# Will this change to a Trainium2 kernel pass its check?

The kernel runs 4 model parts in a row (aimv2, gmlpb, mamba370, rnnt) on the 8 cores of one Trainium2 chip. It is written with Tile and Bass and kept as a source tree under src/, which a build step joins into one file. The check builds it, runs it in the instruction-level simulator with the race detector on, and compares the outputs with a reference. The source before the change passes.

## The change

~~~diff
--- a/src/aimv2/attend.py
+++ b/src/aimv2/attend.py
@@ -54,9 +54,9 @@
             last = nc.tensor.transpose(ps[:, 128 * t:128 * t + 128], k["mixn"][:, t, :], k["ident"][:])
         self.mix_free = k.pe(last)
         k.pe.hold(nc.vector, self.mix_free)
-        for blk, lo, cols, core, cores, off, w in CLASSES:
+        for blk, lo, cols, name, core, cores, off, w in CLASSES:
             if blk == b:
-                out, cells = k["send1"][:, core:core + cores, off:off + w], ps[:, lo:lo + cols]
+                out, cells = k[name][:, core:core + cores, off:off + w], ps[:, lo:lo + cols]
                 if w == A:
                     out, cells = out.rearrange("p c (i j) -> p c i j", i=STEPS), cells.rearrange("p (i c j) -> p c i j", i=STEPS, c=CORES)
                 else:
--- a/src/aimv2/attention.py
+++ b/src/aimv2/attention.py
@@ -42,9 +42,9 @@
             feed.take(PIECES[i])
         norm.run(between)
         own = own_rows(k, k.io[XT + 4])
-        k.pool.hold(nc.sync, k.pool(nc.gpsimd.memset(k["h0"][:], 0.0)))
+        k.pool.hold(nc.gpsimd, k.pool(nc.gpsimd.memset(k["h0"][:], 0.0)))
         rows = vectors.load(k, k.io[XT + 5])
-        k.stream.issue("gu5")
+        k.stream.issue("up4")
         feed.add(project(k, 0, 2, norm, k.bank[2], scaled[0]), project(k, 1, 2, norm, k.bank[3], scaled[1]))
         feed.drain()
         k.act.hold(nc.tensor)
@@ -58,7 +58,7 @@
         k.act.hold(nc.tensor)
         k.pe.hold(nc.gpsimd)
         permute(k)
-        k.stream.issue("down01")
+        k.stream.issue("down00")
         attend.weights(0, 0)
         for b in range(3):
             for g in range(3):
@@ -67,11 +67,12 @@
                 elif b < 2:
                     attend.weights(b + 1, 0)
                 if g == 0 and b:
-                    attend.place(b - 1)
+                    placed = attend.place(b - 1)
                 attend.products(b, g, lambda r: scores.step(1 + r % 2, b + 1))
             attend.normalize(b)
         end = attend.place(2)
-        finished(k, "send1", (k.dve, end))
+        finished(k, "send1a", (k.dve, placed))
+        finished(k, "send1b", (k.dve, end))
         finished(k, list(vectors.PLAN), (k.io[XT + 5], rows))
         finished(k, ["xo_0", "xo_1", "gm_0", "gm_1"], (k.io[XT + 4], own))
 
--- a/src/aimv2/config.py
+++ b/src/aimv2/config.py
@@ -6,7 +6,8 @@
 BLOCKS = [(0, 512), (512, 512), (1024, 256)]
 VTILES = [(0, 4), (4, 4), (8, 2)]
 GROUPS = [(0, 4), (4, 4), (8, 2)]
-CLASSES = [(0, 0, 480, 0, 8, 0, A), (0, 480, 32, 0, 8, A, B), (1, 0, 256, 0, 8, AB, C), (1, 256, 256, 0, 4, ABC, D), (2, 0, 256, 4, 4, ABC, D)]
+CLASSES = [(0, 0, 480, "send1a", 0, 8, 0, A), (0, 480, 32, "send1a", 0, 8, A, B), (1, 0, 256, "send1a", 0, 8, AB, C),
+           (1, 256, 256, "send1b", 0, 4, 0, D), (2, 0, 256, "send1b", 4, 4, 0, D)]
 GROUP_TOKENS = [(0, ABC), (ABC, D)]
 HID_GROUPS = [(0, 3), (3, 3), (6, 3), (9, 3), (12, 3), (15, 3), (18, 3), (21, 1)]
 
--- a/src/aimv2/dense.py
+++ b/src/aimv2/dense.py
@@ -2,25 +2,36 @@
 from src.aimv2.gate_up import gate_up
 from src.aimv2.project import norm, project
 from src.common.dims import ACT, GELU, LN_EXP, SILU
+from src.common.feed import warm
 from src.common.section import finished, section
 from src.gmlpb import dense_in
 from src.gmlpb.loads import constants
+from src.gmlpb.position import Turn
 from src.mamba370 import weights
-ISSUE = {1: "win0", 2: "down11", 3: "wout0", 5: "wzv", 6: "mwo00", 7: "mwo01"}
+ISSUE = {1: "win2", 2: "down10", 3: "down12", 5: "wout1", 6: "wpg", 7: "mwo00"}
 def dense(k):
     nc = k.nc
     with section(k, "aimv2_dense"):
         rows = constants(k, k.io[0])
         ready = k.act(nc.scalar.activation(k["hf"][:, 1:2], k["hdt"][:, 1:2], ACT.Exp))
         added, c = project(k)
-        k.stream.issue("win1")
+        k.stream.issue("down02")
+        turn = Turn(k)
+        turn.tiles(k.bank[4:6])
         ready = norm(k, added, c)
         nc.scalar.preload_act_table_set(SILU)
+        for _ in range(2):
+            copied = turn.copy(nc.scalar, k.act)
         ready = gate_up(k, ready, lambda g: k.stream.issue(ISSUE[g]) if g in ISSUE else None)
         nc.scalar.preload_act_table_set(LN_EXP)
+        copied[0].hold(nc.tensor, copied[1])
         ready = down_first(k, 0, k.bank[4], ready)
+        turn.tiles([k.bank[5], k.bank[7]])
+        warm(k, k.bank[3], 6)
         ready = dense_in.norm_in(k, ready, [k.bank[6]])
         nc.scalar.preload_act_table_set(GELU)
+        for _ in range(2):
+            copied = turn.copy(nc.scalar, k.act)
         k.io[0].hold(nc.tensor, rows)
         k.io[0].hold(nc.vector, rows)
         done = dense_in.second_half(k, ready, k.bank[0:3])
@@ -29,11 +40,17 @@
         ready = dense_in.rstd_second(k, c)
         send = dense_in.scale_second(k, ready)
         finished(k, "gvn", (k.dve, send))
-        finished(k, ["bank0", "bank1", "bank2"], (k.act, done[2]), (k.pe, k.pe.n))
         nc.scalar.preload_act_table_set(GELU)
         banks = [k.bank[b] for b in (3, 6, 7, 5)]
+        copied[0].hold(nc.tensor, copied[1])
         counts = dense_in.first_half(k, banks)
+        k.act.hold(nc.tensor, done[2])
+        turn.tiles(k.bank[0:3] + [k.bank[4]])
         dense_in.gelu_first(k, counts, banks)
-        weights.fold(k)
-        down_first(k, 1, k.bank[4])
+        for _ in range(4):
+            turned = turn.copy(nc.vector, k.dve)
+        finished(k, "wposT", turned, (k.act, copied[1]))
+        finished(k, ["bank0", "bank1", "bank2"], turned, (k.pe, k.pe.n))
+        weights.halves(k)
+        weights.fold(k, 0)
 
--- a/src/aimv2/loads.py
+++ b/src/aimv2/loads.py
@@ -19,14 +19,14 @@
     lane.dma(k.nc.sync.dma_start(out=k["wqkv"][:, :, i, :], in_=k.ins[f"aimv2_w_{'qkv'[i]}"].rearrange("(k p) n -> p k n", p=128)))
 def own_rows(k, lane):
     nc, x, g = k.nc, k.ins["aimv2_x"], k.ins["aimv2_g_m"]
-    pid = nc.sync.partition_id()
+    pid = nc.gpsimd.partition_id()
     abc, d = k["xo_0"], k["xo_1"]
-    lane.dma(nc.sync.dma_start(out=abc[0:A, :], in_=x[0:480, :].rearrange("(i r) f -> i r f", i=10)[:, bass.ds(pid * 6, 6), :]))
+    lane.dma(nc.gpsimd.dma_start(out=abc[0:A, :], in_=x[0:480, :].rearrange("(i r) f -> i r f", i=10)[:, bass.ds(pid * 6, 6), :]))
     for out, lo, hi, n in ((abc[A:AB, :], 480, 512, B), (abc[AB:ABC, :], 512, 768, C)):
-        lane.dma(nc.sync.dma_start(out=out, in_=x[lo:hi, :][bass.ds(pid * n, n), :]))
+        lane.dma(nc.gpsimd.dma_start(out=out, in_=x[lo:hi, :][bass.ds(pid * n, n), :]))
     for n in range(2):
-        lane.dma(nc.sync.dma_start(out=d[D * n:D * n + D, :], in_=x[768:1280, 512 * n:512 * n + 512][bass.ds(pid * D, D), :]))
-        lane.dma(nc.sync.dma_start(out=k["gm_1"][D * n:D * n + D, :], in_=g[512 * n:512 * n + 512].partition_broadcast(D)))
-    lane.dma(nc.sync.dma_start(out=k["gm_0"][:], in_=g.partition_broadcast(ABC)))
+        lane.dma(nc.gpsimd.dma_start(out=d[D * n:D * n + D, :], in_=x[768:1280, 512 * n:512 * n + 512][bass.ds(pid * D, D), :]))
+        lane.dma(nc.gpsimd.dma_start(out=k["gm_1"][D * n:D * n + D, :], in_=g[512 * n:512 * n + 512].partition_broadcast(D)))
+    lane.dma(nc.gpsimd.dma_start(out=k["gm_0"][:], in_=g.partition_broadcast(ABC)))
     return lane.n
 
--- a/src/aimv2/plan.py
+++ b/src/aimv2/plan.py
@@ -1,7 +1,7 @@
 from src.aimv2.config import DIM, T
 from src.common.arena import RECV
 from src.common.arena import WORK as W
-from src.common.dims import ABC, BF16, F32, OWN
+from src.common.dims import ABC, BF16, D, F32, OWN
 XT, XN, PT = 5, 4, 8
 PLAN = {
     "hT": (W, [128, 8, T], BF16),
@@ -21,11 +21,13 @@
     "nmb0": (W + 48128, [128, 512], BF16),
     "nmb1": (W + 49152, [128, 512], BF16),
     "mixn": (W + 50176, [128, 4, 128], BF16),
-    "send1": (W + 51200, [128, 8, OWN], BF16),
+    "send1a": (W + 51200, [128, 8, ABC], BF16),
+    "send1b": (W + 52736, [128, 8, D], BF16),
     "mx": (W + 53760, [128, 10, 4], F32),
     "nm": (W + 53920, [128, 10], F32),
     "rinv": (W + 53984, [128, 12], F32),
-    "recv1": (RECV, [128, 8, OWN], BF16),
+    "recv1a": (RECV, [128, 8, ABC], BF16),
+    "recv1b": (RECV + 1536, [128, 8, D], BF16),
     "x1_0": (W, [ABC, DIM], F32),
     "x1_1": (W + 4096, [128, 512], F32),
     "h2_0": (W + 6144, [ABC, DIM], BF16),
--- a/src/aimv2/project.py
+++ b/src/aimv2/project.py
@@ -2,19 +2,19 @@
 from src.common.flips import flip, flip_out
 from src.common.norms import rstd
 def project(k):
-    nc, pe, dve, recv = k.nc, k.pe, k.dve, k["recv1"]
+    nc, pe, dve = k.nc, k.pe, k.dve
     x0, x1 = k["x1_0"], k["x1_1"]
     out = []
     for n in range(2):
         for h in range(8):
             k.stream.ready(nc.tensor, f"wo{h // 4}")
-            last = nc.tensor.matmul(k.bank[n][0:ABC, :], recv[:, h, 0:ABC], k[f"wo{h // 4}"][:, h % 4, 512 * n:512 * n + 512], start=h == 0, stop=h == 7)
+            last = nc.tensor.matmul(k.bank[n][0:ABC, :], k["recv1a"][:, h, :], k[f"wo{h // 4}"][:, h % 4, 512 * n:512 * n + 512], start=h == 0, stop=h == 7)
         pe.hold(nc.vector, pe(last))
         cols = slice(512 * n, 512 * n + 512)
         out.append(dve(nc.vector.tensor_tensor(x0[:, cols], k.bank[n][0:ABC, :], k["xo_0"][:, cols], ALU.add)))
     for h in range(8):
         for n in range(2):
-            last = nc.tensor.matmul(k.bank[2][D * n:D * n + D, :], recv[:, h, ABC:ABC + D], k[f"wo{h // 4}"][:, h % 4, 512 * n:512 * n + 512], start=h == 0, stop=h == 7)
+            last = nc.tensor.matmul(k.bank[2][D * n:D * n + D, :], k["recv1b"][:, h, :], k[f"wo{h // 4}"][:, h % 4, 512 * n:512 * n + 512], start=h == 0, stop=h == 7)
     c = pe(last)
     for j in range(2):
         k.stream.release(f"wo{j}", pe, c)
--- a/src/common/arena.py
+++ b/src/common/arena.py
@@ -7,7 +7,8 @@
 WORK = 22 * KB
 RING = 86 * KB
 SLOT = 8 * KB
-SLOTS = 15
+SLOTS = 14
+EXTRA = RING + SLOT * SLOTS
 class Arena:
     def __init__(self, nc):
         self.nc = nc
--- a/src/common/exchange.py
+++ b/src/common/exchange.py
@@ -1,6 +1,9 @@
-def send(kit, out, src, pattern, rearrange=False):
-    with kit.tc.collective(replica_groups=[list(range(8))], shared_outs=[out], sems=1) as cc:
-        how = {"rearrange": pattern} if rearrange else {"repeat": pattern}
-        inc = cc.remote_dma_broadcast_einops(out, src, remote_sem=cc.sems[0], **how)
-        cc.wait_inc(cc.sems[0], inc, acquire=[out])
+def send(k, *moves):
+    with k.tc.collective(replica_groups=[list(range(8))], shared_outs=[m[0] for m in moves], sems=len(moves)) as cc:
+        counts = []
+        for sem, (out, src, pattern) in zip(cc.sems, moves):
+            how = "rearrange" if "S" in pattern.split("->")[0] else "repeat"
+            counts.append(cc.remote_dma_broadcast_einops(out, src, remote_sem=sem, **{how: pattern}))
+        for sem, count, (out, _, _) in zip(cc.sems, counts, moves):
+            cc.wait_inc(sem, count, acquire=[out])
 
--- a/src/common/outputs.py
+++ b/src/common/outputs.py
@@ -1,13 +1,12 @@
 from src.common import exchange
-from src.common.dims import A, AB, ABC, BF16, CORES, D, STEPS, rows_a
-def gather(k, name, src, shape):
-    g = k.nc.dram_tensor(name, [CORES, *shape], BF16)
-    exchange.send(k, g[:], src, "R p f -> S R p f")
-    return g
-def store(k, out, g, width, rows):
+from src.common.dims import A, AB, ABC, BF16, CORES, D, SEQ
+def gather(k, *sources):
+    out = [k.nc.dram_tensor(name, [CORES, *t.shape], BF16) for name, t in sources]
+    exchange.send(k, *[(g[:], t, "R p f -> S R p f") for g, (_, t) in zip(out, sources)])
+    return out
+def store(k, out, g, rows):
     start = k.nc.sync.dma_start
-    for c in range(CORES):
-        start(out=rows_a(out, width)[c], in_=g[c, 0:A, :].rearrange("(i j) f -> i j f", i=STEPS))
+    start(out=out[0:480, :].rearrange("(i c j) f -> c i (j f)", c=CORES, j=SEQ), in_=g[:, 0:A, :].rearrange("c (i j) f -> c i (j f)", j=SEQ))
     if rows >= AB:
         start(out=out[480:512, :].rearrange("(c r) f -> c r f", c=8), in_=g[:, A:AB, :])
     if rows >= ABC:
--- a/src/common/vectors.py
+++ b/src/common/vectors.py
@@ -13,12 +13,13 @@
     "hdt": (CONST + 4320, [4, 8], BF16),
     "hf": (CONST + 4352, [4, 8], F32),
     "h0": (CONST + 4384, [128, 128], BF16),
+    "ghalf": (CONST + 4640, [128, 4], F32),
 }
 def column(k, name, n):
     return k["cols"][:, FIRST[name]:FIRST[name] + n]
 def load(k, lane):
     nc, ins, rows = k.nc, k.ins, k["rows"]
-    start, pid = nc.sync.dma_start, nc.sync.partition_id()
+    start, pid = nc.gpsimd.dma_start, nc.gpsimd.partition_id()
     for name, lo in FIRST.items():
         if name != "taps":
             src = ins[name].rearrange("(k p) -> k p", p=128)
--- a/src/gmlpb/dense_out.py
+++ b/src/gmlpb/dense_out.py
@@ -1,6 +1,8 @@
+from src.aimv2.down import down_rest
 from src.common.dims import ABC, ALU
 from src.common.section import finished, section
 from src.mamba370.own import norm_in
+from src.mamba370.weights import tap_diagonals
 def dense_out(k):
     nc, pe, dve = k.nc, k.pe, k.dve
     with section(k, "gmlpb_out"):
@@ -16,9 +18,10 @@
         c = pe(nc.tensor.matmul(k.bank[5][0:ABC, :], k["ones"][row, 0:ABC], k["brow"][row, 0:512], start=False, stop=True))
         for h in range(2):
             k.stream.release(f"wout{h}", pe, c)
-        k.stream.issue("rdn1")
         pe.hold(nc.vector, c)
         c = dve(nc.vector.tensor_tensor(y[:], k.bank[5][0:ABC, :], k["y0_0"][:, 0:512], ALU.add))
         finished(k, "y1", (dve, c))
         finished(k, "send4", (dve, norm_in(k, c, k.bank[6])))
+        down_rest(k, k.bank[4])
+        tap_diagonals(k)
 
--- a/src/gmlpb/plan.py
+++ b/src/gmlpb/plan.py
@@ -1,9 +1,10 @@
-from src.common.arena import RECV
+from src.common.arena import EXTRA, RECV
 from src.common.arena import WORK as W
 from src.common.dims import ABC, BF16, CORES, F32
 from src.gmlpb.config import DIM, HALF, T
+WPP = [W + 12352, W + 13888, W + 16640, W + 18176, *(EXTRA + 1536 * i for i in range(4))]
 PLAN = {
-    **{f"wpp{i}": (W + 1536 * i, [ABC, CORES, ABC], BF16) for i in range(8)},
+    **{f"wpp{i}": (WPP[i], [ABC, CORES, ABC], BF16) for i in range(8)},
     "y1": (W + 15552, [ABC, DIM], BF16),
     "wposT": (W + 20480, [ABC, CORES, T], BF16),
     "gs": (W + 41728, [ABC, HALF], BF16),
--- a/src/gmlpb/position.py
+++ b/src/gmlpb/position.py
@@ -1,5 +1,4 @@
 from src.common.dims import A, AB, ABC, BF16
-from src.common.lanes import Ring
 def permute(k):
     g = k.nc.gpsimd
     for t in range(8):
@@ -12,16 +11,21 @@
         if t % 4 == 3:
             k.stream.release(name, k.pool, c)
     return c
-def turn(k):
-    nc, ring = k.nc, Ring([k.bank[6], k.bank[7]])
-    for t in range(8):
-        bank = ring.take(nc.tensor)
-        ps = bank[:].bitcast(BF16)[0:ABC, 0:768].rearrange("p (c t) -> p c t", c=8)
-        for c in range(8):
-            last = nc.tensor.transpose(ps[:, c], k[f"wpp{t}"][:, c, :], k["ident"][0:ABC, 0:ABC])
-        count = k.pe(last)
-        engine, lane = (nc.vector, k.dve) if t % 2 else (nc.scalar, k.act)
+class Turn:
+    def __init__(self, k):
+        self.k, self.done, self.open = k, 0, []
+    def tiles(self, banks):
+        k = self.k
+        for bank in banks:
+            ps, t = bank[:].bitcast(BF16)[0:ABC, 0:768].rearrange("p (c t) -> p c t", c=8), self.done
+            for c in range(8):
+                last = k.nc.tensor.transpose(ps[:, c], k[f"wpp{t}"][:, c, :], k["ident"][0:ABC, 0:ABC])
+            self.open.append((t, ps, k.pe(last)))
+            self.done += 1
+    def copy(self, engine, lane):
+        k = self.k
+        t, ps, count = self.open.pop(0)
         k.pe.hold(engine, count)
-        copy = engine.tensor_copy if t % 2 else engine.copy
-        ring.give((lane, lane(copy(k["wposT"][:, :, ABC * t:ABC * t + ABC], ps))))
+        copy = engine.copy if engine is k.nc.scalar else engine.tensor_copy
+        return lane, lane(copy(k["wposT"][:, :, ABC * t:ABC * t + ABC], ps))
 
--- a/src/gmlpb/spatial.py
+++ b/src/gmlpb/spatial.py
@@ -1,8 +1,8 @@
-from src.aimv2.down import down_rest
+from src.aimv2.down import down_first
 from src.common.dims import ABC
 from src.common.section import finished, section
 from src.gmlpb.config import TILE
-from src.mamba370.weights import tap_diagonals
+from src.mamba370.weights import fold
 def spatial(k):
     nc, pe = k.nc, k.pe
     with section(k, "gmlpb_spatial"):
@@ -22,7 +22,7 @@
         finished(k, "send3", copied[2], copied[3])
         for b in range(4):
             finished(k, f"bank{b}", (pe, pe.n), copied[b])
-        tap_diagonals(k)
-        down_rest(k, k.bank[4])
-        k.stream.issue("rup1")
+        down_first(k, 1, k.bank[4])
+        fold(k, 1)
+        fold(k, 2)
 
--- a/src/mamba370/plan.py
+++ b/src/mamba370/plan.py
@@ -5,12 +5,11 @@
 PLAN = {
     "wf": (W + 6144, [128, 4, 772], BF16),
     "dtap": (W + 41728, [128, 16, 128], BF16),
-    "ghalf": (W + 46336, [128, 4], F32),
     "hn": (W + 16896, [AB, 512], BF16),
     "mjunk": (W + 17920, [AB, 512], BF16),
     "send4": (W + 18944, [128, 4, AB], BF16),
     "mstats": (W + 64896, [128, 8], F32),
-    "recv4": (RECV + 8704, [128, 4, CORES, AB], BF16),
+    "recv4": (RECV + 8704, [128, CORES, 4, AB], BF16),
     "mhT": (W + 20480, [128, 4, T], BF16),
     "pre": (W + 24576, [128, 4, 516], BF16),
     "u": (W + 28704, [128, 4, T], BF16),
--- a/src/mamba370/project.py
+++ b/src/mamba370/project.py
@@ -7,8 +7,8 @@
     ready = []
     for t, (engine, lane) in enumerate(((nc.vector, k.dve), (nc.scalar, k.act), (nc.vector, k.dve), (nc.gpsimd, k.pool))):
         copy = engine.copy if engine is nc.scalar else engine.tensor_copy
-        ready.append((lane, lane(copy(hT[:, t, 0:480].rearrange("p (i c j) -> p i c j", i=STEPS, c=CORES), recv[:, t, :, 0:A].rearrange("p c (i j) -> p i c j", i=STEPS)))))
-    ready.append((k.dve, k.dve(nc.vector.tensor_copy(hT[:, :, 480:512].rearrange("p k (c j) -> p k c j", c=CORES), recv[:, :, :, A:AB]))))
+        ready.append((lane, lane(copy(hT[:, t, 0:480].rearrange("p (i c j) -> p i c j", i=STEPS, c=CORES), recv[:, :, t, 0:A].rearrange("p c (i j) -> p i c j", i=STEPS)))))
+    ready.append((k.dve, k.dve(nc.vector.tensor_copy(hT[:, :, 480:512].rearrange("p k (c j) -> p k c j", c=CORES), recv[:, :, :, A:AB].rearrange("p c k j -> p k c j")))))
     return ready
 class Project:
     def __init__(self, k, banks, conv_banks):
--- a/src/mamba370/sequence.py
+++ b/src/mamba370/sequence.py
@@ -11,6 +11,8 @@
         for lane, c in in_order(k):
             lane.hold(nc.tensor, c)
         ran = steps(k, p, k.bank[0])
+        k.pe.hold(nc.sync)
+        k.stream.issue("rdn1")
         nc.scalar.preload_act_table_set(EXP)
         p.tile(2, nc.scalar, k.act)
         p.tile(3, nc.vector, k.dve)
--- a/src/mamba370/weights.py
+++ b/src/mamba370/weights.py
@@ -1,32 +1,24 @@
 from src.common.dims import ALU
 from src.common.vectors import column
-from src.mamba370.config import Z
-def fold(k):
-    nc, dve, wf, cols, taps = k.nc, k.dve, k["wf"], column(k, "mamba370_g_a", 8), column(k, "taps", 16)
-    k.stream.ready(nc.vector, "wzv", "wpg")
+def halves(k):
+    taps = column(k, "taps", 16)
+    k.dve(k.nc.vector.tensor_scalar(taps, taps, 0.5, None, ALU.mult))
+    k.dve(k.nc.vector.tensor_scalar(k["ghalf"][:], column(k, "mamba370_g_a", 8)[:, 4:8], 0.5, None, ALU.mult))
+def fold(k, part):
+    nc, dve, wf, cols = k.nc, k.dve, k["wf"], column(k, "mamba370_g_a", 8)
+    name, src, n = ("wpg", k["wpg"], 260) if part == 2 else ("wzv", k["wzv"][:, part], 256)
+    k.stream.ready(nc.vector, name)
+    lo, g, half = 256 * part, k["ghalf"][:] if part == 0 else cols[:, 4:8], (0.5, ALU.mult) if part == 0 else (None,)
+    for kt in range(4):
+        last = nc.vector.tensor_scalar(wf[:, kt, lo:lo + n], src[:, kt, 0:n], cols[:, kt:kt + 1], half[0], ALU.mult, *half[1:])
+    dve(last)
     dve.hold(nc.vector)
-    parts = ((0, k["wzv"][:, 0], 256), (256, k["wzv"][:, 1], 256), (512, k["wpg"], 260))
-    for lo, src, n in parts:
-        for kt in range(4):
-            if lo == Z:
-                last = nc.vector.tensor_scalar(wf[:, kt, lo:lo + n], src[:, kt, 0:n], cols[:, kt:kt + 1], 0.5, ALU.mult, ALU.mult)
-            else:
-                last = nc.vector.tensor_scalar(wf[:, kt, lo:lo + n], src[:, kt, 0:n], cols[:, kt:kt + 1], None, ALU.mult)
-    dve(last)
-    dve(nc.vector.tensor_scalar(taps, taps, 0.5, None, ALU.mult))
-    half = dve(nc.vector.tensor_scalar(k["ghalf"][:], cols[:, 4:8], 0.5, None, ALU.mult))
-    dve.hold(nc.vector, half)
-    for lo, src, n in parts:
-        g = k["ghalf"][:] if lo == Z else cols[:, 4:8]
-        for kt in range(4):
-            last = nc.vector.scalar_tensor_tensor(wf[:, kt, lo:lo + n], src[:, kt + 4, 0:n], g[:, kt:kt + 1], wf[:, kt, lo:lo + n], ALU.mult, ALU.add)
-    c = dve(last)
-    for name in ("wzv", "wpg"):
-        k.stream.release(name, dve, c)
+    for kt in range(4):
+        last = nc.vector.scalar_tensor_tensor(wf[:, kt, lo:lo + n], src[:, kt + 4, 0:n], g[:, kt:kt + 1], wf[:, kt, lo:lo + n], ALU.mult, ALU.add)
+    k.stream.release(name, dve, dve(last), last=part > 0)
 def tap_diagonals(k):
     nc = k.nc
-    k.dve.hold(nc.gpsimd)
     for j in range(16):
-        last = nc.gpsimd.tensor_scalar(k["dtap"][:, j, :], k["ident"][:], column(k, "taps", 16)[:, j:j + 1], None, ALU.mult)
-    k.pool(last)
+        last = nc.vector.tensor_scalar(k["dtap"][:, j, :], k["ident"][:], column(k, "taps", 16)[:, j:j + 1], None, ALU.mult)
+    k.dve(last)
 
--- a/src/schedule.py
+++ b/src/schedule.py
@@ -5,7 +5,6 @@
 from src.common.dims import A, AB, ABC
 from src.common.section import section
 from src.gmlpb import loads as gmlpb_loads
-from src.gmlpb import position
 from src.gmlpb.dense_out import dense_out
 from src.gmlpb.spatial import spatial
 from src.mamba370 import loads as mamba_loads
@@ -18,22 +17,25 @@
     outs = k.outs
     consts.build(k)
     attention(k)
-    exchange.send(k, k["recv1"][:], k["send1"][:], "R e S t -> S e R t", rearrange=True)
-    with section(k, "gmlpb_position"):
-        position.turn(k)
+    turn = "R e S t -> S e R t"
+    exchange.send(k, (k["recv1a"][:], k["send1a"][:], turn), (k["recv1b"][:], k["send1b"][:], turn))
+    with section(k, "vectors"):
         vectors.turn(k, k.bank[4:6])
     dense(k)
-    exchange.send(k, k["recv2"][:], k["gvn"][:].rearrange("p (s f) -> p s f", s=8), "R t S f -> S t R f", rearrange=True)
+    exchange.send(k, (k["recv2"][:], k["gvn"][:].rearrange("p (s f) -> p s f", s=8), "R t S f -> S t R f"))
     spatial(k)
-    exchange.send(k, k["recv3"][:], k["send3"][:], "R f S q t -> S f R q t", rearrange=True)
+    exchange.send(k, (k["recv3"][:], k["send3"][:], "R f S q t -> S f R q t"))
     dense_out(k)
-    exchange.send(k, k["recv4"][:], k["send4"][:], "R p q l -> S p q R l")
+    exchange.send(k, (k["recv4"][:], k["send4"][:], "R p q l -> S p R q l"))
     sequence(k)
-    exchange.send(k, k["recv5"][:], k["send5"][:], "R p S f l -> S p R f l", rearrange=True)
+    exchange.send(k, (k["recv5"][:], k["send5"][:], "R p S f l -> S p R f l"))
     last(k)
-    outputs.store(k, outs[0], outputs.gather(k, "y0_first", k["y0_0"][:], [ABC, 1024]), 1024, ABC)
-    outputs.store_last(k, outs[0], outputs.gather(k, "y0_last", k["y0_1"][:], [128, 512]))
-    outputs.store(k, outs[1], outputs.gather(k, "y1_all", k["y1"][:], [ABC, 512]), 512, ABC)
-    outputs.store(k, outs[2], outputs.gather(k, "y2_all", k["y2"][:], [AB, 1024]), 1024, AB)
-    outputs.store(k, outs[3], outputs.gather(k, "y3_all", k["y3"][:], [A, 512]), 512, A)
+    first, rest, y1 = outputs.gather(k, ("y0_first", k["y0_0"][:]), ("y0_rest", k["y0_1"][:]), ("y1_all", k["y1"][:]))
+    outputs.store(k, outs[0], first, ABC)
+    outputs.store_last(k, outs[0], rest)
+    outputs.store(k, outs[1], y1, ABC)
+    y2, = outputs.gather(k, ("y2_all", k["y2"][:]))
+    outputs.store(k, outs[2], y2, AB)
+    y3, = outputs.gather(k, ("y3_all", k["y3"][:]))
+    outputs.store(k, outs[3], y3, A)
 
~~~

## Review

The diff moves the loads of vectors.load and own_rows from nc.sync to nc.gpsimd, and adds tile ghalf at CONST + 4640 in src/common/vectors.py. Which lanes, holds and tiles does the whole of src/common/vectors.py set, and what do its turn and load read and write?

~~~text
$ cat -n src/common/vectors.py | sed -n '1,60p'
1	import concourse.bass as bass
2	from src.common.arena import CONST
3	from src.common.dims import BF16, F32
4	from src.common.flips import flip, flip_out
5	FIRST = {"gmlpb_g_a0": 0, "gmlpb_b_a0": 4, "mamba370_g_a": 8, "mamba370_g_o": 16, "taps": 32, "rnnt_g_m": 48, "rnnt_b_m": 52, "rnnt_b_mup": 56}
6	ROWS = 72
7	PLAN = {
8	    "rows": (CONST + 3488, [ROWS, 128], BF16),
9	    "cols": (CONST + 3744, [128, ROWS], F32),
10	    "urows": (CONST + 4032, [16, 96], BF16),
11	    "ucols": (CONST + 4224, [96, 16], F32),
12	    "skip": (CONST + 4288, [128, 2], BF16),
13	    "hdt": (CONST + 4320, [4, 8], BF16),
14	    "hf": (CONST + 4352, [4, 8], F32),
15	    "h0": (CONST + 4384, [128, 128], BF16),
16	}
17	def column(k, name, n):
18	    return k["cols"][:, FIRST[name]:FIRST[name] + n]
19	def load(k, lane):
20	    nc, ins, rows = k.nc, k.ins, k["rows"]
21	    start, pid = nc.sync.dma_start, nc.sync.partition_id()
22	    for name, lo in FIRST.items():
23	        if name != "taps":
24	            src = ins[name].rearrange("(k p) -> k p", p=128)
25	            lane.dma(start(out=rows[lo:lo + src.shape[0], :], in_=src))
26	    taps, lo = ins["mamba370_taps"], FIRST["taps"]
27	    for f in range(2):
28	        lane.dma(start(out=rows[lo + 4 * f:lo + 4 * f + 4, :], in_=taps[:, bass.ds(pid * 256 + 128 * f, 128)]))
29	        lane.dma(start(out=rows[lo + 8 + 4 * f:lo + 12 + 4 * f, :], in_=taps[:, 2048 + 128 * f:2176 + 128 * f]))
30	    lane.dma(start(out=k["urows"][:], in_=ins["gmlpb_b_in0"][0:1536].rearrange("(u p) -> u p", p=96)))
31	    for h in range(4):
32	        out = k["skip"][64 * (h % 2):64 * (h % 2) + 64, h // 2:h // 2 + 1]
33	        lane.dma(start(out=out, in_=ins["mamba370_skip"][h:h + 1].partition_broadcast(64), allow_slow_non_contiguous=True))
34	    for i, n in enumerate(("dt_bias", "a_log")):
35	        lane.dma(start(out=k["hdt"][:, i:i + 1], in_=ins[f"mamba370_{n}"].unsqueeze(1), allow_slow_non_contiguous=True))
36	    for g in range(4):
37	        lane.dma(start(out=k["h0"][32 * g:32 * g + 6, :], in_=ins["rnnt_h0"][:, 128 * g:128 * g + 128]))
38	    return lane.n
39	def turn(k, banks):
40	    view, c = flip(k, banks[0], k["rows"], ROWS, 1)
41	    flip_out(k, k["cols"][:].unsqueeze(1), view, c)
42	    view, c = flip(k, banks[1], k["urows"], 16, 1, 96)
43	    flip_out(k, k["ucols"][:].unsqueeze(1), view, c)
44	    k.dve(k.nc.vector.tensor_copy(k["hf"][:, 0:1], k["hdt"][:, 0:1]))
~~~

Lines 36-37 write h0 by DMA into partitions 32g to 32g+5, over the memset that attention issues on nc.gpsimd; the tiles are at CONST + 3488 to 4640, and turn reads rows, urows and hdt. The diff now holds nc.gpsimd on k.pool itself. Does hold in src/common/lanes.py (named by the import the diff removes) still make the queue wait when the engine is the lane's own?

~~~text
$ cat -n src/common/lanes.py | sed -n '1,80p'
1	class Lane:
2	    def __init__(self, tc, name):
3	        self.sem, self.n, self.seen = tc.alloc_semaphore(name), 0, {}
4	    def restart(self):
5	        self.n, self.seen = 0, {}
6	    def __call__(self, inst, by=1):
7	        inst.then_inc(self.sem, by)
8	        self.n += by
9	        return self.n
10	    def dma(self, inst):
11	        return self(inst, 16)
12	    def hold(self, engine, count=None):
13	        count = self.n if count is None else count
14	        if count > self.seen.get(engine.engine, 0):
15	            engine.wait_ge(self.sem, count)
16	            self.seen[engine.engine] = count
17	class Ring:
18	    def __init__(self, items):
19	        self.items, self.turn = list(items), -1
20	        self.credit = [None] * len(self.items)
21	    def restart(self):
22	        self.credit = [None] * len(self.items)
23	    def take(self, *engines):
24	        self.turn += 1
25	        credit = self.credit[self.turn % len(self.items)]
26	        for lane, count in credit or ():
27	            for engine in engines:
28	                lane.hold(engine, count)
29	        return self.items[self.turn % len(self.items)]
30	    def give(self, *credit, back=0):
31	        self.credit[(self.turn - back) % len(self.items)] = credit
~~~

The vectors.py lines give h0 and its neighbours but not their sizes against the arena. The diff also changes placements, the ring's slots and EXTRA. Which W, RECV, CONST or RING placements does the whole of src/ contain, and could ghalf, recv1b or wpp4 to wpp7 meet one of them?

~~~text
$ grep -rnE '\((W|RECV|CONST|RING|STATS)\b[^)]*, \[|KB|SLOT|W \+ ' src
src/aimv2/plan.py:7:    "hT": (W, [128, 8, T], BF16),
src/aimv2/plan.py:8:    "wqkv": (W + 20480, [128, 8, 3, 128], BF16),
src/aimv2/plan.py:9:    "qT": (W + 26624, [128, T], BF16),
src/aimv2/plan.py:10:    "kT": (W + 29184, [128, T], BF16),
src/aimv2/plan.py:11:    "v": (W + 31744, [128, 10, 132], BF16),
src/aimv2/plan.py:12:    "garows": (W + 34400, [8, 128], BF16),
src/aimv2/plan.py:13:    "ga": (W + 34400 + 256, [128, 8], F32),
src/aimv2/plan.py:14:    "stats1": (W + 34688, [128, 2, 16], F32),
src/aimv2/plan.py:15:    "junk0": (W + 34816, [128, DIM], BF16),
src/aimv2/plan.py:16:    "junk1": (W + 36864, [128, DIM], BF16),
src/aimv2/plan.py:17:    **{f"xn{i}": (W + 38912 + 2048 * i, [128, DIM], BF16) for i in range(XN)},
src/aimv2/plan.py:18:    **{f"xt{i}": (W + 47104 + 2048 * i, [128, DIM], BF16) for i in range(XT)},
src/aimv2/plan.py:19:    **{f"pT{i}": (W + 38912 + 1024 * i, [128, 512], BF16) for i in range(PT)},
src/aimv2/plan.py:20:    "diag": (W + 47104, [128, 4, 128], BF16),
src/aimv2/plan.py:21:    "nmb0": (W + 48128, [128, 512], BF16),
src/aimv2/plan.py:22:    "nmb1": (W + 49152, [128, 512], BF16),
src/aimv2/plan.py:23:    "mixn": (W + 50176, [128, 4, 128], BF16),
src/aimv2/plan.py:24:    "send1": (W + 51200, [128, 8, OWN], BF16),
src/aimv2/plan.py:25:    "mx": (W + 53760, [128, 10, 4], F32),
src/aimv2/plan.py:26:    "nm": (W + 53920, [128, 10], F32),
src/aimv2/plan.py:27:    "rinv": (W + 53984, [128, 12], F32),
src/aimv2/plan.py:28:    "recv1": (RECV, [128, 8, OWN], BF16),
src/aimv2/plan.py:29:    "x1_0": (W, [ABC, DIM], F32),
src/aimv2/plan.py:30:    "x1_1": (W + 4096, [128, 512], F32),
src/aimv2/plan.py:31:    "h2_0": (W + 6144, [ABC, DIM], BF16),
src/aimv2/plan.py:32:    "h2_1": (W + 8192, [128, 512], BF16),
src/aimv2/plan.py:33:    "h2T": (W + 9216, [128, 8, OWN], BF16),
src/aimv2/plan.py:34:    "y0_0": (W + 12352, [ABC, DIM], BF16),
src/aimv2/plan.py:35:    "y0_1": (W + 14400, [128, 512], BF16),
src/aimv2/plan.py:36:    "stats2": (W + 15424, [128, 16], F32),
src/aimv2/plan.py:37:    "hid": (W + 32768, [128, 22, OWN], BF16),
src/aimv2/plan.py:38:    "sg0": (W + 39808, [128, 3, OWN], BF16),
src/aimv2/plan.py:39:    "sg1": (W + 40768, [128, 3, OWN], BF16),
src/aimv2/plan.py:40:    "xo_0": (W + 59136, [ABC, DIM], BF16),
src/aimv2/plan.py:41:    "xo_1": (W + 61184, [128, 512], BF16),
src/aimv2/plan.py:42:    "gm_0": (W + 62208, [ABC, DIM], BF16),
src/aimv2/plan.py:43:    "gm_1": (W + 64256, [128, 512], BF16),
src/common/arena.py:3:KB = 1024
src/common/arena.py:4:TOTAL = 206 * KB
src/common/arena.py:6:RECV = 6 * KB
(134 lines in all)
~~~

Lane.hold in src/common/lanes.py lines 12-16 has no test for the lane's own engine, so the memset is waited for on nc.gpsimd before the h0 DMAs if the count is above seen. The placement grep was cut at 40 lines and showed the aimv2 plan and three lines of src/common/arena.py. Which code in src/common/section.py places and finishes tiles?

~~~text
$ grep -rnE . src/common/section.py
1:from contextlib import contextmanager
2:@contextmanager
3:def section(k, name):
4:    for lane in k.lanes:
5:        lane.restart()
6:    k.stream.restart()
7:    k.used, k.early, done = {}, {}, {}
8:    with k.tc.tile_critical(name=name, done=done):
9:        yield
10:        ends = [(lane, lane.n) for lane in k.lanes if lane.n and lane not in k.loose]
11:        for tensor_name, tensor in k.used.items():
12:            for lane, count in k.early.get(tensor_name, ends):
13:                done.setdefault((lane.sem, count), []).append(tensor[:])
14:        for lane in k.lanes:
15:            if lane.n:
16:                done.setdefault((lane.sem, lane.n), [])
17:    k.used = None
18:def finished(k, names, *at):
19:    for n in [names] if isinstance(names, str) else names:
20:        k.early[n] = at
~~~

The src/common/arena.py lines printed so far are 3, 4 and 6; the diff adds EXTRA there and sets SLOTS to 14. What are CONST's extent and the ring's end, and how does the arena allocate the tiles?

~~~text
$ cat -n src/common/arena.py | sed -n '1,60p'
1	from concourse import mybir
2	from src.common.dims import BF16, F32
3	KB = 1024
4	TOTAL = 206 * KB
5	CONST = 0
6	RECV = 6 * KB
7	WORK = 22 * KB
8	RING = 86 * KB
9	SLOT = 8 * KB
10	SLOTS = 15
11	class Arena:
12	    def __init__(self, nc):
13	        self.nc = nc
14	        self.slab = nc.alloc_sbuf_tensor("arena", [128, TOTAL], mybir.dt.uint8)
15	        self.base = 16512
16	        self.bank = [nc.alloc_psum_tensor(f"bank{b}", [128, 512], F32) for b in range(8)]
17	    def place(self, name, offset, shape, dtype=BF16):
18	        return self.nc.alloc_sbuf_tensor_at(name, list(shape), dtype, offset=self.base + offset)
~~~

src/common/section.py lines 10-13 make an early-finished tile depend on its given counts alone, and other tiles on lane.n of lanes outside k.loose. Arena lines 8-10 put the old ring's end at 206 KB, so EXTRA is its freed slot. The issue calls now name other loads. Where does src/ define the stream's classes, names, issue, ready and release?

~~~text
$ grep -rnE 'class |def (issue|ready|release|restart|warm|take)|loose|gu5|up4|down0[0-9]|SLOTS|tile_critical|"w(in|out|zv|pg)|mwo|rup1|rdn1' src
src/aimv2/norm.py:9:class Norm:
src/aimv2/dense.py:9:ISSUE = {1: "win0", 2: "down11", 3: "wout0", 5: "wzv", 6: "mwo00", 7: "mwo01"}
src/aimv2/dense.py:16:        k.stream.issue("win1")
src/aimv2/attention.py:47:        k.stream.issue("gu5")
src/aimv2/attention.py:61:        k.stream.issue("down01")
src/aimv2/scores.py:4:class Scores:
src/aimv2/loads.py:14:FIRST += [("gu5", [128, 2, 8, 256], _two(2560, 256))]
src/aimv2/attend.py:4:class Attend:
src/aimv2/gate_up.py:8:    return "gu5", k["gu5"][:, which, :, 128 * (f - 20):128 * (f - 20) + 128]
src/aimv2/gate_up.py:28:                    if name != "gu5" or which:
src/common/section.py:8:    with k.tc.tile_critical(name=name, done=done):
src/common/section.py:10:        ends = [(lane, lane.n) for lane in k.lanes if lane.n and lane not in k.loose]
src/common/kit.py:4:class Banks:
src/common/kit.py:13:class Kit:
src/common/kit.py:20:        self.kept, self.used, self.loose = {}, None, set()
src/common/arena.py:10:SLOTS = 15
src/common/arena.py:11:class Arena:
src/common/feed.py:1:class Feed:
src/common/feed.py:6:    def take(self, n=1):
src/common/feed.py:20:def warm(k, bank, n, columns=512):
src/common/stream.py:1:from src.common.arena import RING, SLOT, SLOTS
src/common/stream.py:4:class Stream:
src/common/stream.py:7:        self.slot = [Lane(k.tc, f"slot{s}") for s in range(SLOTS)]
src/common/stream.py:9:        self.credit, self.arrival, self.freed = [()] * SLOTS, {}, set()
src/common/stream.py:11:        k.loose |= set(self.slot)
src/common/stream.py:12:    def restart(self):
src/common/stream.py:13:        self.credit, self.arrival = [()] * SLOTS, {}
src/common/stream.py:14:    def issue(self, upto):
src/common/stream.py:18:            s = self.next % SLOTS
src/common/stream.py:19:            old = self.loads[self.next - SLOTS][0] if self.next >= SLOTS else None
src/common/stream.py:30:    def ready(self, engine, *names):
src/common/stream.py:33:                self.slot[self.place[name] % SLOTS].hold(engine, self.arrival[name])
src/common/stream.py:34:    def release(self, name, lane, count, last=True):
src/common/stream.py:35:        s = self.place[name] % SLOTS
src/common/lanes.py:1:class Lane:
src/common/lanes.py:4:    def restart(self):
src/common/lanes.py:17:class Ring:
src/common/lanes.py:21:    def restart(self):
src/common/lanes.py:23:    def take(self, *engines):
src/gmlpb/dense_in.py:10:        out.append((f"win{f // 1024}", f % 1024, step))
(62 lines in all)
~~~

The grep named src/common/stream.py as the holder of issue, ready and release, with slots taken modulo SLOTS at lines 18-19, so 14 slots move the loads from number 14 on. How do lines 1-45 treat a load whose slot's former load is not yet released, a name issued past, and release with last=False?

~~~text
$ cat -n src/common/stream.py | sed -n '1,45p'
1	from src.common.arena import RING, SLOT, SLOTS
2	from src.common.lanes import Lane
3	from src.common.section import finished
4	class Stream:
5	    def __init__(self, k, loads):
6	        self.k, self.loads, self.next = k, loads, 0
7	        self.slot = [Lane(k.tc, f"slot{s}") for s in range(SLOTS)]
8	        self.place = {load[0]: i for i, load in enumerate(loads)}
9	        self.credit, self.arrival, self.freed = [()] * SLOTS, {}, set()
10	        k.lanes += self.slot
11	        k.loose |= set(self.slot)
12	    def restart(self):
13	        self.credit, self.arrival = [()] * SLOTS, {}
14	    def issue(self, upto):
15	        k = self.k
16	        while self.next <= self.place[upto]:
17	            name, shape, parts = self.loads[self.next]
18	            s = self.next % SLOTS
19	            old = self.loads[self.next - SLOTS][0] if self.next >= SLOTS else None
20	            assert old is None or old in self.freed, f"{name} would overwrite {old}, which is still in use"
21	            for lane, count in self.credit[s]:
22	                lane.hold(k.nc.sync, count)
23	            t = k.place(name, RING + SLOT * s, shape)
24	            for where, src in parts(k):
25	                self.slot[s].dma(k.nc.sync.dma_start(out=t[where], in_=src))
26	            self.arrival[name] = self.slot[s].n
27	            self.credit[s] = ()
28	            finished(k, name, (self.slot[s], self.slot[s].n))
29	            self.next += 1
30	    def ready(self, engine, *names):
31	        for name in names:
32	            if name in self.arrival:
33	                self.slot[self.place[name] % SLOTS].hold(engine, self.arrival[name])
34	    def release(self, name, lane, count, last=True):
35	        s = self.place[name] % SLOTS
36	        arrived = [(self.slot[s], self.arrival[name])] if name in self.arrival else []
37	        finished(self.k, name, *arrived, (lane, count))
38	        if last:
39	            self.credit[s] = ((lane, count),)
40	            self.freed.add(name)
~~~

Src/common/section.py and src/common/arena.py leave open who uses h0, ghalf, taps and send or recv tiles. The load order also decides which slot each issue takes. Which lines of src/ read or write h0, ghalf, taps, skip, recv1, wf and dtap, or append to the load lists FIRST and LOADS?

~~~text
$ grep -rnE '"h0"|ghalf|"taps"|"skip"|"wf"|"dtap"|recv[14]"|FIRST|LOADS|_two\(|Stream\(|\["y0_|early' src
src/main.py:25:    k.stream = Stream(k, schedule.LOADS)
src/aimv2/down.py:14:    return dve(nc.vector.tensor_tensor(k["y0_0"][:, cols], bank[0:ABC, :], k["x1_0"][:, cols], ALU.add))
src/aimv2/down.py:26:    return dve(nc.vector.tensor_tensor(k["y0_1"][:], bank[:], k["x1_1"][:], ALU.add))
src/aimv2/project.py:5:    nc, pe, dve, recv = k.nc, k.pe, k.dve, k["recv1"]
src/aimv2/plan.py:28:    "recv1": (RECV, [128, 8, OWN], BF16),
src/aimv2/attention.py:45:        k.pool.hold(nc.sync, k.pool(nc.gpsimd.memset(k["h0"][:], 0.0)))
src/aimv2/loads.py:7:def _two(lo, n):
src/aimv2/loads.py:11:FIRST = [(f"wo{j}", [128, 4, 1024], _cols("aimv2_w_o", 0, 1024, 512 * j, 512 * j + 512)) for j in range(2)]
src/aimv2/loads.py:13:    FIRST += [(f"{m}{_j}", [128, 8, 512], _cols(f"aimv2_w_{m}", 512 * _j, 512)) for m in ("gate", "up")]
src/aimv2/loads.py:14:FIRST += [("gu5", [128, 2, 8, 256], _two(2560, 256))]
src/schedule.py:15:LOADS = [*gmlpb_loads.POSITION, *aimv2_loads.FIRST, *aimv2_loads.DOWN[0], *gmlpb_loads.W_IN, *aimv2_loads.DOWN[1],
src/schedule.py:21:    exchange.send(k, k["recv1"][:], k["send1"][:], "R e S t -> S e R t", rearrange=True)
src/schedule.py:30:    exchange.send(k, k["recv4"][:], k["send4"][:], "R p q l -> S p q R l")
src/schedule.py:34:    outputs.store(k, outs[0], outputs.gather(k, "y0_first", k["y0_0"][:], [ABC, 1024]), 1024, ABC)
src/schedule.py:35:    outputs.store_last(k, outs[0], outputs.gather(k, "y0_last", k["y0_1"][:], [128, 512]))
src/common/section.py:7:    k.used, k.early, done = {}, {}, {}
src/common/section.py:12:            for lane, count in k.early.get(tensor_name, ends):
src/common/section.py:20:        k.early[n] = at
src/common/vectors.py:5:FIRST = {"gmlpb_g_a0": 0, "gmlpb_b_a0": 4, "mamba370_g_a": 8, "mamba370_g_o": 16, "taps": 32, "rnnt_g_m": 48, "rnnt_b_m": 52, "rnnt_b_mup": 56}
src/common/vectors.py:12:    "skip": (CONST + 4288, [128, 2], BF16),
src/common/vectors.py:15:    "h0": (CONST + 4384, [128, 128], BF16),
src/common/vectors.py:18:    return k["cols"][:, FIRST[name]:FIRST[name] + n]
src/common/vectors.py:22:    for name, lo in FIRST.items():
src/common/vectors.py:23:        if name != "taps":
src/common/vectors.py:26:    taps, lo = ins["mamba370_taps"], FIRST["taps"]
src/common/vectors.py:32:        out = k["skip"][64 * (h % 2):64 * (h % 2) + 64, h // 2:h // 2 + 1]
src/common/vectors.py:37:        lane.dma(start(out=k["h0"][32 * g:32 * g + 6, :], in_=ins["rnnt_h0"][:, 128 * g:128 * g + 128]))
src/gmlpb/dense_in.py:15:    x, st, xn = k["y0_0"], k["gstats"], k["gxn"]
src/gmlpb/dense_out.py:21:        c = dve(nc.vector.tensor_tensor(y[:], k.bank[5][0:ABC, :], k["y0_0"][:, 0:512], ALU.add))
src/mamba370/mix.py:50:        k.dve(nc.vector.scalar_tensor_tensor(mix[:], k["u"][:, f, :], k["skip"][:, f:f + 1], self.acc[f][:], ALU.mult, ALU.add))
src/mamba370/project.py:5:    nc, recv, hT = k.nc, k["recv4"], k["mhT"]
src/mamba370/project.py:20:            last = k.nc.tensor.matmul(bank[0:m, :], k["wf"][:, kt, lo:lo + m], k["mhT"][:, kt, :], start=kt == 0, stop=kt == 3)
src/mamba370/project.py:35:            last = nc.tensor.matmul(bank[:], k["dtap"][:, 4 * f + j, :], k["pre"][:, f, 1 + j:513 + j], start=j == 0, stop=j == 3)
src/mamba370/plan.py:6:    "wf": (W + 6144, [128, 4, 772], BF16),
src/mamba370/plan.py:7:    "dtap": (W + 41728, [128, 16, 128], BF16),
src/mamba370/plan.py:8:    "ghalf": (W + 46336, [128, 4], F32),
src/mamba370/plan.py:13:    "recv4": (RECV + 8704, [128, 4, CORES, AB], BF16),
src/mamba370/weights.py:5:    nc, dve, wf, cols, taps = k.nc, k.dve, k["wf"], column(k, "mamba370_g_a", 8), column(k, "taps", 16)
src/mamba370/weights.py:17:    half = dve(nc.vector.tensor_scalar(k["ghalf"][:], cols[:, 4:8], 0.5, None, ALU.mult))
src/mamba370/weights.py:20:        g = k["ghalf"][:] if lo == Z else cols[:, 4:8]
(43 lines in all)
~~~

The stream asserts at line 20 that a slot's former load is in freed, and release with last=False leaves credit and freed alone. Grep showed h0 written at attention.py line 45 and vectors.py line 37 and no reader under the quoted name before the cut at 40. The second down_first, down_rest and tap_diagonals now run in later sections. Which gmlpb tiles lie over x1_0 (W), hid (W + 32768) and dtap (W + 41728)?

~~~text
$ cat -n src/gmlpb/plan.py | sed -n '1,40p'
1	from src.common.arena import RECV
2	from src.common.arena import WORK as W
3	from src.common.dims import ABC, BF16, CORES, F32
4	from src.gmlpb.config import DIM, HALF, T
5	PLAN = {
6	    **{f"wpp{i}": (W + 1536 * i, [ABC, CORES, ABC], BF16) for i in range(8)},
7	    "y1": (W + 15552, [ABC, DIM], BF16),
8	    "wposT": (W + 20480, [ABC, CORES, T], BF16),
9	    "gs": (W + 41728, [ABC, HALF], BF16),
10	    "bs": (W + 44800, [ABC, HALF], BF16),
11	    "brow": (W + 47872, [128, HALF], BF16),
12	    "gxn": (W + 50976, [ABC, DIM], BF16),
13	    "ghT": (W + 52000, [128, 4, ABC], BF16),
14	    "gstats": (W + 52768, [ABC, 32], F32),
15	    "gv": (W + 52896, [ABC, HALF], F32),
16	    "send3": (W + 52896, [ABC, CORES, 2, ABC], BF16),
17	    "prod": (W + 55968, [ABC, 16, ABC], BF16),
18	    "gvn": (W + 59040, [ABC, HALF], BF16),
19	    "uT": (W + 62112, [ABC, 16, ABC], BF16),
20	    "recv2": (RECV + 2560, [ABC, CORES, 192], BF16),
21	    "recv3": (RECV + 5632, [ABC, CORES, 2, ABC], BF16),
22	}
~~~

The lines read so far give the load order only in part, and the 14 slots are taken in that order. Which order do schedule.py LOADS and the lists that build it give, and where is each load released, so that the assertion at stream.py line 20 can be worked through?

~~~text
$ grep -rnE '^LOADS|^ {9}\*|^(FIRST|DOWN|W_IN|W_OUT|POSITION|[A-Z_]+) \+?= ?[\[(].*(\[128|\[ABC|for )|^    (FIRST|DOWN)|release\(|stream\.issue|KTS|^ISSUE|mamba_loads|rnnt_loads' src
src/aimv2/down.py:11:        k.stream.release(f"down{n}{j}", pe, c, last=last_use)
src/aimv2/down.py:24:            k.stream.release(f"down{n}{j}", pe, c)
src/aimv2/project.py:20:        k.stream.release(f"wo{j}", pe, c)
src/aimv2/dense.py:9:ISSUE = {1: "win0", 2: "down11", 3: "wout0", 5: "wzv", 6: "mwo00", 7: "mwo01"}
src/aimv2/dense.py:16:        k.stream.issue("win1")
src/aimv2/dense.py:19:        ready = gate_up(k, ready, lambda g: k.stream.issue(ISSUE[g]) if g in ISSUE else None)
src/aimv2/attention.py:47:        k.stream.issue("gu5")
src/aimv2/attention.py:61:        k.stream.issue("down01")
src/aimv2/loads.py:11:FIRST = [(f"wo{j}", [128, 4, 1024], _cols("aimv2_w_o", 0, 1024, 512 * j, 512 * j + 512)) for j in range(2)]
src/aimv2/loads.py:13:    FIRST += [(f"{m}{_j}", [128, 8, 512], _cols(f"aimv2_w_{m}", 512 * _j, 512)) for m in ("gate", "up")]
src/aimv2/loads.py:14:FIRST += [("gu5", [128, 2, 8, 256], _two(2560, 256))]
src/aimv2/loads.py:15:DOWN = [[(f"down{n}{j}", [128, 8, 512], _down(n, j, cnt)) for j, cnt in enumerate((8, 8, 6))] for n in range(2)]
src/aimv2/gate_up.py:29:                        k.stream.release(name, pe, c)
src/schedule.py:11:from src.mamba370 import loads as mamba_loads
src/schedule.py:14:from src.rnnt import loads as rnnt_loads
src/schedule.py:15:LOADS = [*gmlpb_loads.POSITION, *aimv2_loads.FIRST, *aimv2_loads.DOWN[0], *gmlpb_loads.W_IN, *aimv2_loads.DOWN[1],
src/schedule.py:16:         *gmlpb_loads.W_OUT, *mamba_loads.W_IN, *mamba_loads.W_OUT[0], *rnnt_loads.GATES, *mamba_loads.W_OUT[1], *rnnt_loads.DENSE]
src/common/stream.py:34:    def release(self, name, lane, count, last=True):
src/gmlpb/dense_in.py:69:        k.stream.release(f"win{j}", pe, pe.n)
src/gmlpb/dense_out.py:18:            k.stream.release(f"wout{h}", pe, c)
src/gmlpb/dense_out.py:19:        k.stream.issue("rdn1")
src/gmlpb/loads.py:17:POSITION = [(f"wp{h}", [ABC, 4, T], _w_pos(h)) for h in range(2)]
src/gmlpb/loads.py:18:W_IN = [(f"win{j}", [128, 4, 1024], _w_in(j)) for j in (1, 2, 0)]
src/gmlpb/loads.py:19:W_OUT = [(f"wout{h}", [ABC, 8, DIM], _w_out(h)) for h in range(2)]
src/gmlpb/position.py:13:            k.stream.release(name, k.pool, c)
src/gmlpb/spatial.py:27:        k.stream.issue("rup1")
src/mamba370/own.py:37:        k.stream.release(f"mwo{n}{h}", pe, c)
src/mamba370/weights.py:25:        k.stream.release(name, dve, c)
src/mamba370/loads.py:12:W_IN = [("wzv", [128, 2, 8, 256], _zv), ("wpg", [128, 8, 260], _pg)]
src/mamba370/loads.py:13:W_OUT = [[(f"mwo{n}{h}", [128, 8, 512], _out(n, h)) for h in range(2)] for n in range(2)]
src/rnnt/drive.py:22:        k.stream.release(f"rin{h}", pe, c)
src/rnnt/loop.py:60:        k.stream.release(f"rback{h}", pe, pe.n)
src/rnnt/mlp.py:35:        k.stream.release(name, pe, pe.n)
src/rnnt/loads.py:13:GATES = [(f"rin{h}", [128, 2, 3, 512], _gates("rnnt_w_in", h, [(0, 0, 3)])) for h in range(2)]
src/rnnt/loads.py:14:GATES += [(f"rback{h}", [128, 2, 3, 512], _gates("rnnt_w_back", h, [(0, 2, 1), (1, 0, 2)])) for h in range(2)]
src/rnnt/loads.py:15:DENSE = [("rwo", [128, 4, 512], _plain("rnnt_w_o", 0, 512, 0, 512))]
src/rnnt/loads.py:16:DENSE += [(f"rup{h}", [128, 4, 1024], _plain("rnnt_w_mup", 1024 * h, 1024, 0, 512)) for h in range(2)]
src/rnnt/loads.py:17:DENSE += [(f"rdn{h}", [128, 8, 512], _plain("rnnt_w_mdown", 0, 512, 1024 * h, 1024 * h + 1024)) for h in range(2)]
~~~

LOADS places wp0 to rdn1 at 0 to 40, so 14 slots need wo0 and wo1 freed for down01 and down02, which project.py line 20 does. wpp0 now spans W + 12352 to 13888, over y0_0. Turn.tiles takes banks 4 and 5 before norm, then 5 and 7. Which banks does gate_up in src/aimv2 use, with which holds?

~~~text
$ grep -rnE 'bank|Ring|ring|hold|on_group|then\(|after\(|^def |if name' src/aimv2/gate_up.py
3:from src.common.lanes import Ring
4:def _weight(k, which, f):
9:def gate_up(k, ready, issue):
12:    banks = Ring([(k.bank[2 * i], k.bank[2 * i + 1]) for i in range(2)])
13:    dve.hold(nc.tensor, ready)
16:        pair = banks.take(nc.tensor)
28:                    if name != "gu5" or which:
33:        pe.hold(nc.scalar, read[0])
35:            dve.hold(nc.scalar, sg_read[g - 2])
37:        act.hold(nc.vector, c)
38:        pe.hold(nc.vector, read[1])
40:        banks.give((act, c), (dve, sg_read[g]))
~~~

Whether norm in src/aimv2/project.py touches banks 4 or 5 is not yet shown, nor are the values of Z and SEQ that the diff replaces by part 0 and uses in outputs, nor the readers of h0. Which lines give bank uses in project.py, Z, SEQ, and h0 in the whole tree?

~~~text
$ grep -rnE '^(.*, )?(Z|SEQ)\b.*=|SEQ =|\bh0\b|flip_out\(|flip\(|def turn|def flip|preload_act|partition_id|k\.pe\.hold\(nc\.sync|issue\("r' src
src/aimv2/norm.py:43:    def turn(self, i):
src/aimv2/norm.py:46:        self.view, self.turned[i] = flip(k, self.banks[i % 2], k[f"xn{i % XN}"], 128, 8)
src/aimv2/norm.py:48:        self.drained[i] = flip_out(self.k, self.k["hT"][:, :, 128 * i:128 * i + 128], self.view, self.turned[i])
src/aimv2/project.py:24:    x0, x1, h0, h1 = k["x1_0"], k["x1_1"], k["h2_0"], k["h2_1"]
src/aimv2/project.py:28:        act(nc.scalar.activation(h0[:, cols], x0[:, cols], ACT.Square, scale=1 / 32, accum_out=st[0:ABC, n:n + 1]))
src/aimv2/project.py:35:    scaled = [dve(nc.vector.scalar_tensor_tensor(h0[:, 512 * n:512 * n + 512], x0[:, 512 * n:512 * n + 512], st[0:ABC, 3:4], k["gm_0"][:, 512 * n:512 * n + 512],
src/aimv2/project.py:45:        view, c = flip(k, k.bank[6 + n], h0[:, 512 * n:512 * n + 512], ABC, 4)
src/aimv2/project.py:46:        last = flip_out(k, h2T[:, 4 * n:4 * n + 4, 0:ABC], view, c)
src/aimv2/project.py:50:    view, c = flip(k, k.bank[0], h1[:], 128, 4)
src/aimv2/dense.py:18:        nc.scalar.preload_act_table_set(SILU)
src/aimv2/dense.py:20:        nc.scalar.preload_act_table_set(LN_EXP)
src/aimv2/dense.py:23:        nc.scalar.preload_act_table_set(GELU)
src/aimv2/dense.py:27:        nc.scalar.preload_act_table_set(LN_EXP)
src/aimv2/dense.py:33:        nc.scalar.preload_act_table_set(GELU)
src/aimv2/attention.py:17:        nc.scalar.preload_act_table_set(LN_EXP)
src/aimv2/attention.py:45:        k.pool.hold(nc.sync, k.pool(nc.gpsimd.memset(k["h0"][:], 0.0)))
src/aimv2/loads.py:22:    pid = nc.sync.partition_id()
src/aimv2/qkv.py:7:    view, c = flip(k, bank, k["garows"], 8, 1)
src/aimv2/qkv.py:8:    return flip_out(k, k["ga"][:].unsqueeze(1), view, c)
src/common/dims.py:6:STEPS, SEQ = 10, 6
src/common/consts.py:31:    g.affine_select(out=t[:, :, 0:SEQ], in_=t[:, :, 0:SEQ], compare_op=ALU.not_equal, fill=1.0, base=0, pattern=[[-SEQ, STEPS], [-1, SEQ]], channel_multiplier=1)
src/common/vectors.py:15:    "h0": (CONST + 4384, [128, 128], BF16),
src/common/vectors.py:21:    start, pid = nc.sync.dma_start, nc.sync.partition_id()
src/common/vectors.py:37:        lane.dma(start(out=k["h0"][32 * g:32 * g + 6, :], in_=ins["rnnt_h0"][:, 128 * g:128 * g + 128]))
src/common/vectors.py:39:def turn(k, banks):
src/common/vectors.py:40:    view, c = flip(k, banks[0], k["rows"], ROWS, 1)
src/common/vectors.py:41:    flip_out(k, k["cols"][:].unsqueeze(1), view, c)
src/common/vectors.py:42:    view, c = flip(k, banks[1], k["urows"], 16, 1, 96)
src/common/vectors.py:43:    flip_out(k, k["ucols"][:].unsqueeze(1), view, c)
src/common/flips.py:2:def flip(k, bank, src, n, tiles, width=128):
src/common/flips.py:8:def flip_out(k, out, view, count, cols=None):
src/gmlpb/dense_in.py:19:    view, c = flip(k, banks[0], xn[:], ABC, 4)
src/gmlpb/dense_in.py:20:    return flip_out(k, k["ghT"][:], view, c, column(k, "gmlpb_g_a0", 8))
src/gmlpb/dense_out.py:19:        k.stream.issue("rdn1")
src/gmlpb/position.py:15:def turn(k):
src/gmlpb/spatial.py:27:        k.stream.issue("rup1")
src/mamba370/config.py:2:Z, VAL, PUT, GET, DT = 0, 256, 512, 640, 768
src/mamba370/sequence.py:14:        nc.scalar.preload_act_table_set(EXP)
src/mamba370/own.py:13:    view, c = flip(k, bank, k["hn"][:], AB, 4)
src/mamba370/own.py:14:    return flip_out(k, k["send4"][:], view, c)
(50 lines in all)
~~~

The greps answered: Z is 0 and SEQ 6 with STEPS 10, so part 0 is the Z part; gate_up line 12 uses banks 0 to 3; project.py lines 45 and 50 use banks 6, 7 and 0. No reader of h0 was shown in the cut output. Does the check pass, with the points left open in the trace?

## Verdict

1. The change moves small loads to nc.gpsimd, splits send1, turns wpos inside dense, spreads fold and uses 14 slots.
2. h0: the memset (attention.py:45) was held on nc.sync before the DMAs of vectors.py:36-37. Memset wait and DMAs now both sit on nc.gpsimd; lanes.py:12-16 does not skip a lane's own engine. Closed.
3. Slots: the assertion at stream.py:20 needs wp1 for down00 (15 - 14 = 1), and wo1 for down02 (17 - 14 = 3), freed at project.py:20. Fold keeps wzv unfreed until part 1, before rdn1 is issued in sequence. The gate_up issues likely fit; the callback's place was not read.
4. Memory: wpp4 to wpp7 need 4 * 1536 = 6144 bytes of the freed 8192. wpp0 and wpp1 share bytes with y0_0 and y0_1, but their transposes precede down_first on nc.tensor, and down_first's add likely waits for its later matmul. ghalf starts at 4384 + 256 = 4640, where h0 ends.
5. Banks: gate_up uses 0 to 3, the flips in norm 6, 7 and 0, the first turn 4 and 5. Copies are held before reuse; banks 0 to 2 wait for done[2].
6. Values: Z is 0, so part 0 keeps the halving; recv4 changes pattern and reader together.
7. Open: the bodies of sequence, down.py and spatial, and the readers of h0, were not read. The slot order weighs most and likely holds.

Forecast: passes.

## The check

~~~text
tile_stack_aimv2_gmlpb_mamba370_rnnt.py: 50 modules, 1703 lines
Relative error of output 0 in the simulator: 3.386e-03
Relative error of output 1 in the simulator: 5.303e-03
Relative error of output 2 in the simulator: 7.127e-03
Relative error of output 3 in the simulator: 8.398e-03
1 passed
~~~

## What the pass rests on

The changed kernel passed, with relative errors from 3.386e-03 to 8.398e-03. The h0 memset and the h0 DMAs now start on the same engine, with one wait between. Do the pages in docs/ say whether an engine's own program order covers a DMA that it starts after one of its instructions?

~~~text
$ grep -rnE '(same engine|program order|in order|pipelin|race detector).*|DMA.*(queue|trigger).*(order|wait)' docs
(library or docs, not printed)
~~~

Beside the h0 memset, what stands on nc.gpsimd and on the pool lane in attention.py around lines 35-62, and would another wait cover the memset before the h0 DMAs?

~~~text
$ cat -n src/aimv2/attention.py | sed -n '12,62p'
12	PIECES = (0, 0, 0, 3, 3, 3, 3, 3, 4, 4)
13	def attention(k):
14	    nc = k.nc
15	    with section(k, "aimv2_attention"):
16	        norm = Norm(k, k.bank[0:2])
17	        nc.scalar.preload_act_table_set(LN_EXP)
18	        norm.load(0)
19	        ga, w = k.io[XT], k.io[XT + 1:]
20	        ga.dma(nc.sync.dma_start(out=k["garows"][:], in_=k.ins["aimv2_g_a"].rearrange("(k p) -> k p", p=128)))
21	        norm.load(1)
22	        norm.load(2)
23	        norm.load(3)
24	        qkv_weight(k, 0, w[0])
25	        norm.load(4)
26	        qkv_weight(k, 1, w[1])
27	        warm(k, k.bank[7], 12)
28	        gains(k, ga, k.bank[2])
29	        feed, scaled = Feed(), {}
30	        def between(i):
31	            if i == 1:
32	                scaled[0] = (k.dve, scale_weight(k, 0, w[0], nc.vector, k.dve))
33	            if i == 3:
34	                scaled[1] = (k.dve, scale_weight(k, 1, w[1], nc.vector, k.dve))
35	                qkv_weight(k, 2, w[2])
36	                scaled[2] = (k.pool, scale_weight(k, 2, w[2], nc.gpsimd, k.pool))
37	                feed.add(project(k, 0, 0, norm, k.bank[2], scaled[0]), project(k, 1, 0, norm, k.bank[3], scaled[1]))
38	            if i == 6:
39	                feed.add(values(k, 0, norm, k.bank[4], scaled[2]))
40	            if i == 7:
41	                feed.add(project(k, 0, 1, norm, k.bank[2], scaled[0]), project(k, 1, 1, norm, k.bank[3], scaled[1]))
42	            feed.take(PIECES[i])
43	        norm.run(between)
44	        own = own_rows(k, k.io[XT + 4])
45	        k.pool.hold(nc.gpsimd, k.pool(nc.gpsimd.memset(k["h0"][:], 0.0)))
46	        rows = vectors.load(k, k.io[XT + 5])
47	        k.stream.issue("up4")
48	        feed.add(project(k, 0, 2, norm, k.bank[2], scaled[0]), project(k, 1, 2, norm, k.bank[3], scaled[1]))
49	        feed.drain()
50	        k.act.hold(nc.tensor)
51	        k.dve.hold(nc.tensor)
52	        scores = Scores(k, k.bank[0:2])
53	        attend = Attend(k, scores, [k.bank[b] for b in (2, 3, 6, 7)], k.bank[4:6])
54	        feed.add(values(k, 1, norm, k.bank[5], scaled[2]), values(k, 2, norm, k.bank[4], scaled[2]))
55	        while feed.take():
56	            scores.step(2, 0)
57	        scores.step(12, 0)
58	        k.act.hold(nc.tensor)
59	        k.pe.hold(nc.gpsimd)
60	        permute(k)
61	        k.stream.issue("down00")
62	        attend.weights(0, 0)
~~~

Lines 45-46 of attention.py show no other wait between memset and vectors.load. Does the detector report the h0 pair once the hold is gone?

The hold on k.pool at attention.py line 45 makes nc.gpsimd wait until the memset of h0 has completed before vectors.load starts the four DMAs that write rows 32g to 32g + 5 of h0. After the change both stand on nc.gpsimd, and starting a DMA there likely does not show that the memset has finished its writes. Without the wait, nothing orders the zeros against the DMA's bytes, which is a write-write data race on h0.

~~~diff
--- a/src/aimv2/attention.py
+++ b/src/aimv2/attention.py
@@ -42,7 +42,7 @@
             feed.take(PIECES[i])
         norm.run(between)
         own = own_rows(k, k.io[XT + 4])
-        k.pool.hold(nc.gpsimd, k.pool(nc.gpsimd.memset(k["h0"][:], 0.0)))
+        k.pool(nc.gpsimd.memset(k["h0"][:], 0.0))
         rows = vectors.load(k, k.io[XT + 5])
         k.stream.issue("up4")
         feed.add(project(k, 0, 2, norm, k.bank[2], scaled[0]), project(k, 1, 2, norm, k.bank[3], scaled[1]))
~~~

The build succeeds and the race detector raises RaceCondition on tile h0, between the gpsimd memset of attention.py:45 and a gpsimd DMA of vectors.py, in aimv2_attention.

~~~text
tile_stack_aimv2_gmlpb_mamba370_rnnt.py: 50 modules, 1703 lines
E   concourse.bass_interp.WorkerRaceCondition: Worker process crashed during simulation: 1 (exit code 1), 2 (exit code 1), 3 (exit code 1), 4 (exit code 1), 5 (exit code 1), 6 (exit code 1), 7 (exit code 1), 8 (exit code 1)
E   Worker 1 raised bass_rust.RaceCondition: Single-core race (core 0)
E   WRITE(timed_kernel/h0_490) without proper synchronization with prior op WRITE(timed_kernel/h0_490) which is Pool instruction #31, but this WRITE is only synchronized with Pool instructions through #11. The current op is SDMA packets on SWDGE queue 0 (qPoolDynamic) engines 0,1,2,3,4,5 (#26 on engine 0).
E   Prior Instruction I-491 :  PL Memset out=[dt.bfloat16@timed_kernel/h0_490_set:[[128, 128], [1, 128]]] mode=Const constant=0  update:S[pool]++1 layer=timed_kernel
E   Current Instruction I-516 :  PL DMACopy out=[dt.bfloat16@timed_kernel/h0_490_set:[[128, 6], [1, 128]]] in=[dt.bfloat16@rnnt_h0_set:[[512, 6], [1, 128]]] queue=qPoolDynamic mode=Copy oob_is_err=True cce_op=AluOpType.bypass single_packet=False ant_dge_precooked=False  update:S[io10]+=16 layer=timed_kernel
E   Prior WRITE AP: PhysicalAccessPattern(ap=[[128, 128], [1, 128]], offset=0, dtype=dt.bfloat16, dynamic_ap_info=None, memref='timed_kernel/h0_490', memsetref='timed_kernel/h0_490_set', shape_register=None, bass_ap=None)
E   Current WRITE AP: PhysicalAccessPattern(ap=[[128, 6], [1, 128]], offset=0, dtype=dt.bfloat16, dynamic_ap_info=None, memref='timed_kernel/h0_490', memsetref='timed_kernel/h0_490_set', shape_register=None, bass_ap=None)
E   Shadow view of prior WRITE:217
E   Shadow view of current WRITE:310
E   Prior Instruction Traceback:
E     File "test_sim_stack_aimv2_gmlpb_mamba370_rnnt.py", line 1161, in test_tile_stack_aimv2_gmlpb_mamba370_rnnt
E       _rtest()
E     File "test_sim_stack_aimv2_gmlpb_mamba370_rnnt.py", line 867, in test_tile_stack_aimv2_gmlpb_mamba370_rnnt
E       _ret = tile_stack_aimv2_gmlpb_mamba370_rnnt_kernel(tc, ins, outs)
E     File "src/main.py:26, in tile_stack_aimv2_gmlpb_mamba370_rnnt_kernel
E       schedule__run(k)
E     File "src/schedule.py:19, in schedule__run
E       aimv2_attention__attention(k)
E     File "src/aimv2/attention.py:45, in aimv2_attention__attention
E       k.pool(nc.gpsimd.memset(k["h0"][:], 0.0))
E   Current Instruction Traceback:
E     File "test_sim_stack_aimv2_gmlpb_mamba370_rnnt.py", line 1161, in test_tile_stack_aimv2_gmlpb_mamba370_rnnt
E       _rtest()
E     File "test_sim_stack_aimv2_gmlpb_mamba370_rnnt.py", line 867, in test_tile_stack_aimv2_gmlpb_mamba370_rnnt
E       _ret = tile_stack_aimv2_gmlpb_mamba370_rnnt_kernel(tc, ins, outs)
E     File "src/main.py:26, in tile_stack_aimv2_gmlpb_mamba370_rnnt_kernel
E       schedule__run(k)
E     File "src/schedule.py:19, in schedule__run
E       aimv2_attention__attention(k)
E     File "src/aimv2/attention.py:46, in aimv2_attention__attention
E       rows = common_vectors__load(k, k.io[aimv2_plan__XT + 5])
E     File "src/common/vectors.py:38, in common_vectors__load
E       lane.dma(start(out=k["h0"][32 * g:32 * g + 6, :], in_=ins["rnnt_h0"][:, 128 * g:128 * g + 128]))
E   caused by RuntimeError: in instruction I-516: OpDebugInfo(OpDebugInfoData { op_name: None, tensorizer_id: None, filename: Some("tile_stack_aimv2_gmlpb_mamba370_rnnt.py"), lineno: Some(309), bass_funcname: Some("common_vectors__load"), kernel_name: Some("test_tile_stack_aimv2_gmlpb_mamba370_rnnt:timed_kernel"), 
E   (The other workers' errors are in this exception's `raised`, and on stderr.)
1 failed
~~~

## Why

The change starts the DMAs of vectors.load on nc.gpsimd, the engine that also issues the memset of h0 at src/aimv2/attention.py:45. The hold on the pool semaphore moved with them from nc.sync to nc.gpsimd, and the changed kernel passed. With that hold alone removed, worker 1 raised RaceCondition: the h0 DMA of vectors.py:38 on qPoolDynamic was synchronized with Pool instructions only through #11, while the memset is #31. This isolates the hold for that pair; no run isolates the new slots, placements, banks or split exchange, which only the pass covers. In these runs, h0 held when the engine starting its DMAs first waited for the memset's count, and raced when memset and DMAs shared nc.gpsimd without that wait.

Read before the verdict: src/common/vectors.py:1-60, src/common/lanes.py:1-80, src/common/arena.py:1-60, src/common/stream.py:1-45, src/gmlpb/plan.py:1-40.
